# Will this change to a Trainium2 kernel pass its check?

The kernel runs 4 model parts in a row (deberta, vae, musicgen, opt350) on the 8 cores of one Trainium2 chip. It is written with Tile and Bass and kept as a source tree under src/, which a build step joins into one file. The check builds it, runs it in the instruction-level simulator with the race detector on, and compares the outputs with a reference. The source before the change passes.

## The change

~~~diff
--- a/src/deberta/attention.py
+++ b/src/deberta/attention.py
@@ -1,6 +1,7 @@
 from concourse import mybir
 from src.common.gemm import backwards
 from src.deberta.config import HEADS, TOKENS
+from src.deberta.qkv import keep_values, value_pairs
 ALU, ACT = mybir.AluOpType, mybir.ActivationFunctionType
 LOWEST = -3.0e38
 UNITS = 5 * HEADS
@@ -50,6 +51,8 @@
     def turn(self, u):
         if u < UNITS:
             self.pe.after(self.act, self.at["exp"][u])
+        if u == 0:
+            self.pe.after(self.act, max(self.at.pop(("v", 6)), self.at.pop(("v", 7))))
         if u > 0:
             self.pe.after(self.dve, max(self.at["keep_a"].get(u - 1, 0), self.at["send"].get(u - 4, 0)))
         if u < UNITS:
@@ -71,6 +74,14 @@
         self.pe.after(self.dve, self.at["out"][u])
         ps = self.arena.bank_bf(6)[p0:128, 512:640]
         self.at["turn_out"][u] = self.pe.up(self.nc.tensor.transpose(ps, self.d.mix[:, i, c0:c0 + 128 - p0], self.k.consts.eye[:]))
+    def values(self, i, bank):
+        ps = self.arena.bank(bank)[:, 0:384]
+        if ("v", bank) in self.at:
+            self.pe.after(self.act, self.at["v", bank])
+        for out, lhsT, rhs, start, stop in value_pairs(self.d, i, ps):
+            mm = self.nc.tensor.matmul(out, lhsT, rhs, start=start, stop=stop)
+        self.act.after(self.pe, self.pe.up(mm))
+        self.at["v", bank] = self.act.up(keep_values(self.nc.scalar.copy, self.d, i, ps))
     def keep_a(self, u):
         self.dve.after(self.pe, self.at["turn_out"].get(u - 3, self.at["turn_a"][u]))
         if u > 1:
@@ -113,6 +124,11 @@
         live = lambda back: 0 <= n - back < UNITS
         if live(-1):
             self.score(n + 1)
+        if n == 0:
+            self.values(4, 6)
+            self.values(6, 7)
+        if n == 1:
+            self.values(8, 6)
         if live(0):
             self.top(n)
             self.negate(n)
@@ -139,7 +155,8 @@
         s.dve.last(d.mixA, d.mix, d.b, *d.s, *d.pT, *d.win, d.small, psum)
         s.act.last(*d.s, *d.p, *d.pT, d.small, psum)
         s.pool.last(d.small)
-        s.pe.last(*d.qT, *d.kT, *d.p, *d.pT, d.v, d.mix, k.consts.eye, psum)
+        s.pe.last(*d.qT, *d.kT, *d.p, *d.pT, d.v, d.mix, d.xT, d.w_qkv[2], k.consts.eye, psum)
+        s.act.last(d.v)
     send_early()
     with k.sections.open("d_attend_end") as s:
         a.enter(s)
--- a/src/deberta/qkv.py
+++ b/src/deberta/qkv.py
@@ -4,6 +4,13 @@
 from src.deberta.config import DIM, KB, QUERIES, TOKENS
 ALU, ACT = mybir.AluOpType, mybir.ActivationFunctionType
 CHUNKS = ((0, 512), (512, 1024), (1024, 1280))
+def value_pairs(d, i, ps):
+    for j in range(2):
+        for a in range(KB):
+            lhsT = d.xT[:, a, 128 * (i + j):128 * (i + j) + 128]
+            yield ps[:, 192 * j:192 * j + 192], lhsT, d.w_qkv[2][:, a, :], a == 0, a == KB - 1
+def keep_values(copy, d, i, ps):
+    return copy(d.v[:, i:i + 2, :], ps.rearrange("p (n c) -> p n c", c=192))
 class Project:
     def __init__(self, k, d, s):
         self.k, self.d, self.s, self.nc = k, d, s, k.nc
@@ -52,14 +59,8 @@
             d.kT[half][0:rows, c0:c1], ps[0:rows], ACT.Identity, bias=d.b[0:rows, 3 * half + 1:3 * half + 2])
         self.group(c1 - c0, needs, pairs, keep, self.act)
     def values(self, i):
-        d, heads = self.d, lambda t: t.rearrange("p (n c) -> p n c", c=192)
-        def pairs(ps):
-            for j in range(2):
-                for a in range(KB):
-                    lhsT = d.xT[:, a, 128 * (i + j):128 * (i + j) + 128]
-                    yield heads(ps)[:, j, :], lhsT, d.w_qkv[2][:, a, :], a == 0, a == KB - 1
-        keep = lambda ps: self.nc.vector.tensor_copy(d.v[:, i:i + 2, :], heads(ps))
-        self.group(384, [self.kept[i], self.kept[i + 1]], pairs, keep, self.dve)
+        keep = lambda ps: keep_values(self.nc.vector.tensor_copy, self.d, i, ps)
+        self.group(384, [self.kept[i], self.kept[i + 1]], lambda ps: value_pairs(self.d, i, ps), keep, self.dve)
     def queries(self, half, c0, c1, needs):
         d, rows = self.d, 128 - 64 * half
         w = d.w_qkv[0][:, :, 128 * half:128 * half + rows]
@@ -88,9 +89,7 @@
         p.turn(6)
         p.keys(1, 0)
         p.turn(7)
-        p.values(4)
         p.turn(8)
-        p.values(6)
         p.turn(9)
         p.keys(0, 1)
         for steps, n in (p.kept[i] for i in (7, 9)):
@@ -98,7 +97,6 @@
         p.dve.after(p.dve)
         picked = p.pick()
         p.keys(1, 1)
-        p.values(8)
         p.keys(0, 2)
         p.keys(1, 2)
         for half in range(2):
--- a/src/opt350/layer.py
+++ b/src/opt350/layer.py
@@ -1,14 +1,15 @@
 from src.common.exchange import Exchange
 from src.opt350 import tail
-def load(k, o):
-    for n, t in (("k", o.k_past), ("v", o.v_past)):
-        source = k.ins[f"opt350_{n}_past"][:, :, :, :].rearrange("(g i) h (n l) e -> g n i h (l e)", g=2, l=2)
-        k.stream.load(t, *((t[64 * g:64 * g + 64], source[g]) for g in range(2)))
-    k.stream.load(o.w["o"], (o.w["o"][:], k.ins["opt350_w_o"][:, :]))
-    for n in ("q", "k", "v", "up"):
-        k.stream.rows(o.w[n], k.ins["opt350_w_" + n][:, :])
-def load_down(k, o):
-    k.stream.rows(o.w["down"], k.ins["opt350_w_down"][:, :])
+def load(k, o, *names):
+    for n in names:
+        if n in ("k_past", "v_past"):
+            t = getattr(o, n)
+            source = k.ins["opt350_" + n][:, :, :, :].rearrange("(g i) h (n l) e -> g n i h (l e)", g=2, l=2)
+            k.stream.load(t, *((t[64 * g:64 * g + 64], source[g]) for g in range(2)))
+        elif n == "o":
+            k.stream.load(o.w["o"], (o.w["o"][:], k.ins["opt350_w_o"][:, :]))
+        else:
+            k.stream.rows(o.w[n], k.ins["opt350_w_" + n][:, :])
 def run(k, o, prepare_ride, ride):
     flat = [part[:].rearrange("p a t -> p (a t)") for part in o.part]
     with Exchange(k, [o.got[0][:], o.got[1][:], ride[0]], 3) as x:
--- a/src/schedule.py
+++ b/src/schedule.py
@@ -42,10 +42,24 @@
     return Params(k, layer, vectors, PARAMS + 512 * slot, k.side)
 def between(k, m, o):
     musicgen.load(k, m, "down")
-    opt350.load(k, o)
+    opt350.load(k, o, "k_past")
     k.consts.cast()
     for p in (k.vp, k.mp, k.op):
         p.turn(7)
+def beside_vae(k, d, e, m, o):
+    def first():
+        ffn.turn_back(k, d)
+        k.stream.hold(e.norms[0].got[:])
+        opt350.load(k, o, "v_past")
+    def second():
+        embed.keys_of_memory(k, m)
+        k.stream.hold(e.norms[1].got[:])
+        opt350.load(k, o, "q", "k", "v", "o")
+    def third():
+        opt_attention.turn_keys(k, o)
+        k.stream.hold(e.norms[2].got[:])
+        opt350.load(k, o, "up")
+    return first, second, third, lambda: opt350.load(k, o, "down")
 def run(tc, ins, outs):
     with ExitStack() as stack:
         stack.enter_context(tc.manual_schedule())
@@ -73,10 +87,7 @@
         k.mp = params(k, "m", "musicgen_", MUSICGEN_VECTORS, 2)
         k.op = params(k, "o", "opt350_", OPT_VECTORS, 3)
         deberta.feed_forward(k, d, lambda: musicgen.load(k, m, "mem", "co", "up"), lambda: between(k, m, o))
-        vae.run(k, e, d.y0T, lambda: ffn.turn_back(k, d))
-        opt350.load_down(k, o)
-        embed.keys_of_memory(k, m)
-        opt_attention.turn_keys(k, o)
+        vae.run(k, e, d.y0T, beside_vae(k, d, e, m, o))
         only = dict(cond=nc.sync.partition_id() == 0)
         stores = [lambda: deberta.store_output(k, d, only), lambda: vae_attention.store_output(k, e, only)]
         musicgen.run(k, m, e.rows, o.xT, [vae_attention.home(e), deberta.home(d)], stores)
--- a/src/vae/attention.py
+++ b/src/vae/attention.py
@@ -29,7 +29,7 @@
 def keys(k, v):
     nc, g, psum = k.nc, v.norms[2], k.arena.psum
     with k.sections.open("v_keys") as s:
-        keep_warm(k, 6, 18)
+        keep_warm(k, 6, 4)
         done = groupnorm.combine(k, s, v, 2, k.vp.span("g_at", KB), k.vp.span("b_at", KB))
         keep_warm(k, 6, 8)
         ready = []
--- a/src/vae/conv.py
+++ b/src/vae/conv.py
@@ -28,7 +28,7 @@
     gain, bias = (k.vp.span(name + "_r" + str(n + 1), KB) for name in ("g", "b"))
     with k.sections.open(f"v_conv{n}") as s:
         pe, act, dve = s.pe, s.act, s.dve
-        keep_warm(k, 6, 18)
+        keep_warm(k, 6, 18 if n == 0 else 6)
         done = groupnorm.combine(k, s, v, n, gain, bias)
         edges.pick(k, s, v, g)
         act.after(dve, done)
--- a/src/vae/layer.py
+++ b/src/vae/layer.py
@@ -9,18 +9,20 @@
             k.stream.load(w, (w[:], k.ins["vae_w_" + n][:, :, :].rearrange("j (a p) c -> p j a c", p=128)))
         else:
             k.stream.rows(v.w[n], k.ins["vae_w_" + n][:, :])
-def run(k, v, y0T, beside_first):
+def run(k, v, y0T, beside):
     got = [g.got for g in v.norms]
     with Exchange(k, [got[0][:], got[1][:], got[2][:], v.got_k[:], v.got_v[:], v.rows[:]], 6) as x:
         conv.prepare(k, v)
         conv.first_stats(k, v, y0T)
         x.gather(0, got[0][:], v.norms[0].pay[:])
         tables.load(k, tables.SILU)
-        beside_first()
+        beside[0]()
         conv.first(k, v, y0T)
         x.gather(1, got[1][:], v.norms[1].pay[:])
+        beside[1]()
         conv.second(k, v, y0T)
         x.gather(2, got[2][:, :, 0:STATS], v.norms[2].pay[:, 0:STATS])
+        beside[2]()
         attention.keys(k, v)
         x.gather(3, v.got_k[:].rearrange("p r b t -> p r (b t)"), v.kT[:].rearrange("p b t -> p (b t)"), hold=True)
         attention.values(k, v)
@@ -28,4 +30,5 @@
         attention.queries(k, v)
         attention.attend(k, v)
         x.hand_over(5, v.rows[:], v.odd[:])
+        beside[3]()
 
~~~

## Review

The change moves three value products of the deberta projection into the attention section and spreads the opt350 loads across the vae phase. The second half of src/deberta/attention.py holds the step order and the section's last-use declarations that the change edits. In which order do the steps run, and which tiles does the section release on which engine?

~~~text
$ cat -n src/deberta/attention.py | sed -n '81,160p'
81	        if u > 1:
82	            self.act.after(self.pe, self.at["mix"][u - 2])
83	        self.at["keep_b"][u] = self.act.up(self.nc.scalar.copy(self.d.pT[u % 2][:, EARLY:10, :], self.turned(7, 10 - EARLY)))
84	    def mix(self, u):
85	        d, h = self.d, u // 5
86	        self.pe.after(self.dve, self.at["keep_a"][u])
87	        self.pe.after(self.act, self.at["keep_b"][u])
88	        if u > 3:
89	            self.pe.after(self.dve, self.at["out"][u - 4])
90	        for r in range(10):
91	            mm = self.nc.tensor.matmul(self.mixed(u), d.pT[u % 2][:, r, :], d.v[:, r, 64 * h:64 * h + 64], start=r == 0, stop=r == 9)
92	        self.at["mix"][u] = self.pe.up(mm)
93	    def mixed(self, u):
94	        return self.scores(u)[:, TOKENS:TOKENS + 64]
95	    def out(self, u):
96	        d, (h, i) = self.d, divmod(u, 5)
97	        inv = d.small[:, u, 3:4]
98	        self.dve.after(self.act, self.at["exp"][u])
99	        self.dve.up(self.nc.vector.reciprocal(inv, d.small[:, u, 2:3]))
100	        self.dve.after(self.pe, self.at["mix"][u])
101	        self.dve.after(self.dve)
102	        self.at["out"][u] = self.dve.up(self.nc.vector.tensor_scalar(d.mix[:, i, 64 * h:64 * h + 64], self.mixed(u), inv, None, ALU.mult))
103	    def send(self, u):
104	        h, i = divmod(u, 5)
105	        rows = slice(0, 128) if h == 1 else slice(64, 128)
106	        ps = backwards(self.arena.bank_bf(6)[rows, 512:640])
107	        to = (self.d.mixA if h == 1 else self.d.mixB)[rows]
108	        to, q = (to[:, :, 0:16], 16) if i == 0 else (to[:, 2 * i - 2:2 * i, 16:80], 64)
109	        self.dve.after(self.pe, self.at["turn_out"][u])
110	        bias = self.d.b[rows, 2:3] if h == 1 else self.d.b[rows, 5:6]
111	        self.at["send"][u] = self.dve.up(self.nc.vector.tensor_scalar(to, ps.rearrange("p (s q) -> p s q", q=q), bias, None, ALU.add))
112	    def tick(self, n):
113	        live = lambda back: 0 <= n - back < UNITS
114	        if live(-1):
115	            self.score(n + 1)
116	        if live(0):
117	            self.top(n)
118	            self.negate(n)
119	        if live(1):
120	            self.exp(n - 1)
121	        if n >= 2:
122	            self.turn(n - 2)
123	        if live(4):
124	            self.out(n - 4)
125	        if live(2):
126	            self.keep_a(n - 2)
127	            self.keep_b(n - 2)
128	        if live(5) and n >= 10:
129	            self.send(n - 5)
130	        if live(3):
131	            self.mix(n - 3)
132	def attend(k, d, send_early):
133	    a, psum = Attention(k, d), k.arena.psum
134	    with k.sections.open("d_attend") as s:
135	        a.enter(s)
136	        a.score(0)
137	        for n in range(UNITS):
138	            a.tick(n)
139	        s.dve.last(d.mixA, d.mix, d.b, *d.s, *d.pT, *d.win, d.small, psum)
140	        s.act.last(*d.s, *d.p, *d.pT, d.small, psum)
141	        s.pool.last(d.small)
142	        s.pe.last(*d.qT, *d.kT, *d.p, *d.pT, d.v, d.mix, k.consts.eye, psum)
143	    send_early()
144	    with k.sections.open("d_attend_end") as s:
145	        a.enter(s)
146	        for n in range(UNITS, UNITS + 5):
147	            a.tick(n)
148	        s.dve.last(d.mixB, d.mix, d.b, *d.pT, d.small, psum)
149	        s.act.last(d.s[0], d.p[0], *d.pT, d.small, psum)
150	        s.pe.last(*d.p, *d.pT, d.v, d.mix, k.consts.eye, psum)
~~~

The lines showed turn(0) at tick 2 and mix(0) at tick 3, so three act copies of d.v would precede keep_b(0) at line 83. They did not show what enters the schedule around them. In src/schedule.py, in which order do the loads, the sections and the vae run stand, and what does the module import for the new beside_vae?

~~~text
$ cat -n src/schedule.py | sed -n '1,80p'
1	from contextlib import ExitStack
2	from src.common import tables
3	from src.common.arena import Arena
4	from src.common.consts import Consts
5	from src.common.map import PARAMS
6	from src.common.params import Params
7	from src.common.section import Sections
8	from src.common.stream import Stream
9	from src.deberta import ffn
10	from src.deberta import layer as deberta
11	from src.deberta import load as deberta_load
12	from src.deberta.config import VECTORS as DEBERTA_VECTORS
13	from src.deberta.plan import Plan as DebertaPlan
14	from src.musicgen import embed, mlp
15	from src.musicgen import layer as musicgen
16	from src.musicgen.config import VECTORS as MUSICGEN_VECTORS
17	from src.musicgen.plan import Plan as MusicgenPlan
18	from src.opt350 import attention as opt_attention
19	from src.opt350 import layer as opt350
20	from src.opt350.config import VECTORS as OPT_VECTORS
21	from src.opt350.plan import Plan as OptPlan
22	from src.vae import attention as vae_attention
23	from src.vae import edges
24	from src.vae import layer as vae
25	from src.vae.config import VECTORS as VAE_VECTORS
26	from src.vae.plan import Plan as VaePlan
27	class Kernel:
28	    def __init__(self, tc, ins, outs, stack):
29	        self.tc, self.nc, self.ins, self.outs = tc, tc.nc, ins, outs
30	        self.arena = Arena(tc, stack)
31	        self.consts = Consts(self.nc, self.arena, 0)
32	        self.sections = Sections(tc, self.nc)
33	        self.stream = Stream(tc, self.nc.sync, "stream", 8)
34	        self.start = Stream(tc, self.nc.scalar, "start", 2)
35	        self.side = Stream(tc, self.nc.gpsimd, "side", 4)
36	    def read_index(self):
37	        self.parity_v = self.nc.vector.partition_id() % 2
38	        self.rank_g = self.nc.gpsimd.partition_id()
39	        self.parity_g = self.rank_g % 2
40	def params(k, layer, prefix, names, slot):
41	    vectors = [(n, k.ins[prefix + n] if n != "time" else k.ins[prefix + n][0, :]) for n in names]
42	    return Params(k, layer, vectors, PARAMS + 512 * slot, k.side)
43	def between(k, m, o):
44	    musicgen.load(k, m, "down")
45	    opt350.load(k, o)
46	    k.consts.cast()
47	    for p in (k.vp, k.mp, k.op):
48	        p.turn(7)
49	def run(tc, ins, outs):
50	    with ExitStack() as stack:
51	        stack.enter_context(tc.manual_schedule())
52	        k = Kernel(tc, ins, outs, stack)
53	        nc = k.nc
54	        d, e, m, o = DebertaPlan(k.arena), VaePlan(k.arena), MusicgenPlan(k.arena), OptPlan(k.arena)
55	        k.read_index()
56	        k.consts.load_eye(k.start)
57	        deberta_load.first(k, d)
58	        tables.load(k, tables.LN_EXP)
59	        nc.gpsimd.keepalive_nop([nc.gpsimd.lower_ap(d.x[3][:])])
60	        deberta_load.second(k, d)
61	        k.stream.hold(d.win[2][:])
62	        deberta_load.third(k, d)
63	        k.dp = params(k, "d", "deberta_", DEBERTA_VECTORS, 0)
64	        vae.load(k, e, "c1", "c2")
65	        deberta.project_and_mix(k, d)
66	        k.stream.hold(d.gotB[64:128])
67	        vae.load(k, e, *"kvqo")
68	        musicgen.load(k, m, "ck", "cv", "q", "k", "v", "o", "cq")
69	        k.dp.turn(7)
70	        edges.load(k, e)
71	        k.consts.load_rest(k.side)
72	        k.vp = params(k, "v", "vae_", VAE_VECTORS, 1)
73	        k.mp = params(k, "m", "musicgen_", MUSICGEN_VECTORS, 2)
74	        k.op = params(k, "o", "opt350_", OPT_VECTORS, 3)
75	        deberta.feed_forward(k, d, lambda: musicgen.load(k, m, "mem", "co", "up"), lambda: between(k, m, o))
76	        vae.run(k, e, d.y0T, lambda: ffn.turn_back(k, d))
77	        opt350.load_down(k, o)
78	        embed.keys_of_memory(k, m)
79	        opt_attention.turn_keys(k, o)
80	        only = dict(cond=nc.sync.partition_id() == 0)
~~~

The attention lines did not show where d.v, d.xT and d.w_qkv lie. In src/deberta/plan.py, which offsets do these tiles have and which tiles share their bytes?

~~~text
$ cat -n src/deberta/plan.py | sed -n '1,54p'
1	from src.common.arena import BF, F32
2	from src.common.map import DEBERTA_DOWN, DEBERTA_TOKENS, DEBERTA_UP, VAE_WORK
3	from src.deberta.config import HALF, HB, KB, MINE, QUERIES, TOKENS, WINDOW
4	class Plan:
5	    def __init__(self, arena):
6	        at = arena.place
7	        self.w_up = [at(f"d_w_up{i}", [128, KB, 768], BF, DEBERTA_UP + 9_216 * i) for i in range(4)]
8	        self.w_down = [at(f"d_w_down{i}", [128, 6, KB * 128], BF, DEBERTA_DOWN + 9_216 * i) for i in range(4)]
9	        o = DEBERTA_TOKENS
10	        self.xT = at("d_xT", [128, KB, TOKENS], BF, o)
11	        self.x = [at(f"d_x{i}", [128, 2, KB * 128], BF, o + 15_360 + 3_072 * i) for i in range(5)]
12	        self.s = [at(f"d_s{i}", [128, TOKENS], F32, o + 15_360 + 5_120 * i) for i in range(2)]
13	        self.p = [at(f"d_p{i}", [128, TOKENS], BF, o + 25_600 + 2_560 * i) for i in range(2)]
14	        o += 30_720
15	        self.w_qkv = [at(f"d_w_{n}", [128, KB, 192], BF, o + 2_304 * i) for i, n in enumerate("qkv")]
16	        o += 6_912
17	        self.kT = [at(f"d_kT{i}", [128, TOKENS], BF, o + 2_560 * i) for i in range(2)]
18	        o += 5_120
19	        self.qT = [at(f"d_qT{i}", [128, QUERIES], BF, o + 1_280 * i) for i in range(2)]
20	        self.v = at("d_v", [128, TOKENS // 128, 192], BF, o + 2_560)
21	        self.mix = at("d_mix", [128, 5, 192], BF, o + 6_400)
22	        o += 8_320
23	        self.win = [at(f"d_win{h}", [128, WINDOW], BF, o + 4_608 * h) for h in range(3)]
24	        o += 13_824
25	        self.pT = [at(f"d_pT{i}", [128, 10, 128], BF, o + 2_560 * i) for i in range(2)]
26	        self.xqT = at("d_xqT", [128, KB, QUERIES], BF, o)
27	        o += 7_680
28	        self.mixA = at("d_mixA", [128, 8, HALF], BF, o)
29	        self.mixB = at("d_mixB", [128, 8, HALF], BF, o + 1_280)
30	        self.gotA = at("d_gotA", [128, 8, HALF], BF, o + 2_560)
31	        self.gotB = at("d_gotB", [128, 8, HALF], BF, o + 3_840)
32	        o += 5_120
33	        self.small = at("d_small", [128, 15, 4], F32, o)
34	        self.b_rows = at("d_b_rows", [3, 192], BF, o + 256)
35	        self.b = at("d_b", [128, 6], F32, o + 640)
36	        o += 672
37	        self.w_oA = at("d_w_oA", [128, 4, KB * 128], BF, o)
38	        self.w_oB = at("d_w_oB", [128, 2, KB * 128], BF, o + 6_144)
39	        o += 9_216
40	        self.xoT = at("d_xoT", [128, KB, MINE], BF, o)
41	        self.end = o + 1_920
42	        o = DEBERTA_TOKENS
43	        self.z = at("d_z", [128, KB, MINE], F32, o)
44	        self.work = at("d_work", [128, KB, MINE], F32, o + 3_840)
45	        self.x1 = at("d_x1", [128, KB, MINE], F32, o + 7_680)
46	        self.x1b = at("d_x1b", [128, KB, MINE], BF, o + 13_440)
47	        o += 15_360
48	        self.sq = at("d_sq", [128, KB, MINE], BF, o + 10_240)
49	        self.zb = at("d_zb", [128, KB, MINE], BF, o + 12_160)
50	        self.hid = at("d_hid", [128, HB, MINE], BF, o)
51	        self.stat = at("d_stat", [128, MINE], F32, o + 7_680)
52	        self.y0T = at("d_y0T", [128, KB, MINE], BF, o + 8_320)
53	        self.y0 = at("d_y0", [HALF, 2, KB * 128], BF, o)
54	        self.home = at("d_home", [HALF, 8, 2, KB * 128], BF, VAE_WORK)
~~~

The schedule's first line for parameters uses PARAMS from src/common/map.py. Which byte regions does the map name, and where do the opt350 weights likely fall?

~~~text
$ cat -n src/common/map.py | sed -n '1,16p'
1	PARAMS = 5_376
2	EDGES = 7_424
3	VAE_WEIGHTS = 7_936
4	MUSICGEN_WORK = VAE_WEIGHTS
5	OPT_WORK = 33_408
6	DEBERTA_UP = VAE_WEIGHTS + 40_960
7	OPT_WEIGHTS = DEBERTA_UP
8	MUSICGEN_DOWN = OPT_WEIGHTS + 16_384
9	DEBERTA_DOWN = DEBERTA_UP + 36_864
10	VAE_WORK = DEBERTA_DOWN
11	DEBERTA_TOKENS = DEBERTA_DOWN + 36_864
12	OPT_DOWN = DEBERTA_TOKENS
13	OPT_TURNED = DEBERTA_TOKENS + 8_192
14	HOME_1 = DEBERTA_TOKENS + 18_432
15	DEBERTA_HEADS = DEBERTA_TOKENS + 30_720
16	MUSICGEN_WEIGHTS = DEBERTA_HEADS
~~~

The diff splits the opt350 loads by name and delays most of them. In src/opt350/plan.py, at which offsets do k_past, v_past and the weights lie?

~~~text
$ cat -n src/opt350/plan.py | sed -n '1,42p'
1	from src.common.arena import BF, F32
2	from src.common.map import OPT_DOWN, OPT_TURNED, OPT_WEIGHTS, OPT_WORK
3	from src.opt350.config import B, DIM, HB, HID, KB, PAST
4	class Plan:
5	    def __init__(self, arena):
6	        at, o = arena.place, OPT_WEIGHTS
7	        self.w = {n: at(f"o_w_{n}", [128, KB, 128], BF, o + 2_048 * i) for i, n in enumerate("qkv")}
8	        self.w["o"] = at("o_w_o", [128, DIM], BF, o + 6_144)
9	        self.w["up"] = at("o_w_up", [128, KB, HID], BF, o + 8_192)
10	        self.w["down"] = at("o_w_down", [128, HB, DIM], BF, OPT_DOWN)
11	        self.k_past = at("o_k_past", [128, B // 2, 2, 128], BF, o + 24_576)
12	        self.v_past = at("o_v_past", [128, B // 2, 2, 128], BF, o + 30_720)
13	        self.kT = at("o_kT", [128, B // 2, 2, 128], BF, OPT_TURNED)
14	        o = OPT_WORK
15	        self.xT = at("o_xT", [128, KB, B], BF, o)
16	        self.q = at("o_q", [128, B], F32, o + 384)
17	        self.k = at("o_k", [128, B], F32, o + 480)
18	        self.v = at("o_v", [128, B], F32, o + 576)
19	        self.q_two = at("o_q_two", [128, B, 2], F32, o + 672)
20	        self.qk = at("o_qk", [128, B, 2], F32, o + 864)
21	        self.q_diag = at("o_q_diag", [128, B, 2 * B], BF, o + 1_056)
22	        o += 3_360
23	        self.p = at("o_p", [2 * B, PAST + 1], F32, o)
24	        self.p16 = at("o_p16", [2 * B, PAST], BF, o + 544)
25	        self.pT = at("o_pT", [128, 2, 2 * B], BF, o + 1_216 + 6_912)
26	        self.new = at("o_new", [2 * B, B], F32, o + 896)
27	        self.small = at("o_small", [128, 4], F32, o + 992)
28	        self.ones = at("o_ones", [128, 1], F32, o + 1_024)
29	        self.vnew = at("o_vnew", [128, B], F32, o + 1_056)
30	        self.mix = at("o_mix", [128, B], BF, o + 1_152)
31	        self.part = [at(f"o_part{i}", [128, KB, B], BF, o + 1_216 + 384 * i) for i in range(2)]
32	        self.got = [at(f"o_got{i}", [128, 8, KB * B], BF, o + 1_984 + 3_072 * i) for i in range(2)]
33	        o += 8_320
34	        self.z = at("o_z", [128, KB, B], F32, o)
35	        self.work = at("o_work", [128, KB, B], F32, o + 768)
36	        self.x1 = at("o_x1", [128, KB, B], F32, o + 1_536)
37	        self.sq = at("o_sq", [128, KB, B], BF, o + 2_304)
38	        self.zb = at("o_zb", [128, KB, B], BF, OPT_WORK + 2_400)
39	        self.x1b = at("o_x1b", [128, KB, B], BF, o + 2_688)
40	        self.stat = at("o_stat", [128, B], F32, o + 3_072)
41	        self.hid = at("o_hid", [128, HB, B], BF, o + 3_168)
42	        self.y = at("o_y", [B, DIM], BF, OPT_WORK)
~~~

The diff places holds and loads between the vae sections. In src/vae/plan.py, at which offsets do the vae tiles lie, including norms, got, rows and the weights?

~~~text
$ cat -n src/vae/plan.py | sed -n '1,48p'
1	from src.common.arena import BF, F32
2	from src.common.map import EDGES, HOME_1, VAE_WEIGHTS, VAE_WORK
3	from src.vae.config import DIM, KB, MINE, PAY, RUN
4	class Norm:
5	    def __init__(self, at, n, o):
6	        self.pay = at(f"v_pay{n}", [128, PAY], F32, o)
7	        self.got = at(f"v_got{n}", [128, 8, PAY], F32, o + 128)
8	        self.sums = at(f"v_sums{n}", [128, 2 * KB], F32, o + 896)
9	        self.mean = at(f"v_mean{n}", [128, 2, KB], F32, o + 928)
10	        self.t = at(f"v_t{n}", [128, 3, KB], F32, o + 960)
11	        self.a = at(f"v_a{n}", [128, KB], F32, o + 1_024)
12	        self.b = at(f"v_b{n}", [128, KB], F32, o + 1_056)
13	class Plan:
14	    def __init__(self, arena):
15	        at, o = arena.place, VAE_WEIGHTS
16	        self.w_c = [at(f"v_w_c{i}", [128, 3, KB, DIM], BF, o + 12_288 * i) for i in range(2)]
17	        o += 24_576
18	        self.w = {n: at(f"v_w_{n}", [128, KB, DIM], BF, o + 4_096 * i) for i, n in enumerate("qkvo")}
19	        o = VAE_WORK
20	        self.got_k = at("v_got_k", [128, 8, KB, MINE], BF, o)
21	        self.got_v = at("v_got_v", [128, 8, DIM], BF, o + 8_192)
22	        o += 16_384
23	        self.norms = [Norm(at, n, o + 1_088 * n) for n in range(3)]
24	        o += 3_264
25	        self.h = at("v_h", [128, KB, 2, RUN + 2], BF, o)
26	        self.y = at("v_y", [128, KB, MINE], F32, o + 1_056)
27	        self.x1 = at("v_x1", [128, KB, MINE], F32, o + 3_104)
28	        o += 5_152
29	        self.edge = at("v_edge", [128, 4, 32], F32, EDGES)
30	        self.picked = at("v_picked", [128, KB, 4, 32], F32, o)
31	        self.ends = at("v_ends", [128, KB, 4], F32, o + 2_048)
32	        self.valid = at("v_valid", [128, 4], F32, o + 2_112)
33	        self.b_time = at("v_b_time", [128, KB], F32, o + 2_144)
34	        self.top = at("v_top", [128, 4], F32, o + 2_176)
35	        self.q = at("v_q", [128, KB, MINE], BF, o)
36	        self.h3 = at("v_h3", [128, KB, MINE], BF, o + 1_024)
37	        o += 2_208
38	        self.kT = at("v_kT", [128, KB, MINE], BF, o)
39	        self.v = at("v_v", [128, DIM], BF, o + 1_024)
40	        self.junk = at("v_junk", [128, 2, KB, MINE], BF, o + 2_048)
41	        self.p = at("v_p", [128, 8 * MINE], BF, o + 2_048)
42	        self.pT = at("v_pT", [128, 8, MINE], BF, o + 4_096)
43	        self.mix = at("v_mix", [128, KB, MINE], BF, o + 6_144)
44	        self.y1T = at("v_y1T", [128, KB, MINE], BF, o + 7_168)
45	        self.y1 = at("v_y1", [128, DIM], BF, o + 2_048)
46	        self.odd = at("v_odd", [64, DIM], BF, o + 3_072)
47	        self.rows = at("v_rows", [128, DIM], BF, o + 8_192)
48	        self.home = at("v_home", [MINE, 8, DIM], BF, HOME_1)
~~~

The diff runs turn_keys before the vae attention keys. In src/opt350/attention.py, what does turn_keys read, write and wait for, and which banks does it use?

~~~text
$ cat -n src/opt350/attention.py | sed -n '1,80p'
1	import concourse.bass as bass
2	from concourse import mybir
3	from src.common.gemm import accumulate
4	from src.opt350.config import B, KB, PAST, SCALE
5	ALU, ACT = mybir.AluOpType, mybir.ActivationFunctionType
6	def turn_keys(k, o):
7	    nc = k.nc
8	    with k.sections.open("o_keys") as s:
9	        s.pool.up(nc.gpsimd.memset(o.q_diag[:], 0.0))
10	        s.pool.up(nc.gpsimd.memset(o.ones[:], 1.0))
11	        for j in range(3):
12	            ps = k.arena.bank_bf(3 + j).rearrange("p (i l t) -> p i l t", i=4, l=2)
13	            for i in range(4):
14	                for l in range(2):
15	                    for h in range(2):
16	                        block = o.k_past[:, 4 * j + i, h, 64 * l:64 * l + 64]
17	                        mm = nc.tensor.transpose(ps[64 * h:64 * h + 64, i, l, :], block, k.consts.eye[:])
18	            s.act.after(s.pe, s.pe.up(mm))
19	            s.act.up(nc.scalar.copy(o.kT[:, 4 * j:4 * j + 4], ps))
20	        s.pool.last(o.q_diag, o.ones)
21	        s.pe.last(o.k_past, k.consts.eye, k.arena.psum)
22	        s.act.last(o.kT, k.arena.psum)
23	def project(k, s, o):
24	    nc, dve = k.nc, s.dve
25	    for i, n in enumerate("qkv"):
26	        s.pe.up(accumulate(nc, k.arena.bank(1 + i)[:, 0:B], [(o.w[n][:, a, :], o.xT[:, a, :]) for a in range(KB)]))
27	    for i, (n, out) in enumerate((("q", o.q), ("k", o.k), ("v", o.v))):
28	        dve.after(s.pe, s.pe.n - 2 + i)
29	        dve.up(nc.vector.tensor_scalar(out[:], k.arena.bank(1 + i)[:, 0:B], k.op.col("b_" + n), None, ALU.add))
30	    two = lambda t: t[:].unsqueeze(2).to_broadcast([128, B, 2])
31	    head = k.consts.head32.unsqueeze(1).to_broadcast([128, B, 2])
32	    flat = o.q_diag[:].rearrange("p b c -> p (b c)")
33	    diagonal = bass.AP(flat.tensor, flat.offset, [flat.ap[0], [2 * B + 2, B], [1, 2]])
34	    dve.after(dve)
35	    s.pe.after(dve, dve.up(nc.vector.tensor_tensor(diagonal, two(o.q), head, ALU.mult)))
36	    dve.up(nc.vector.tensor_tensor(o.q_two[:], two(o.q), head, ALU.mult))
37	    dve.after(dve)
38	    return dve.up(nc.vector.tensor_tensor(o.qk[:], o.q_two[:], two(o.k), ALU.mult))
39	def attend(k, s, o, multiplied):
40	    nc, bank = k.nc, k.arena.bank
41	    pe, act, dve = s.pe, s.act, s.dve
42	    scores = bank(4)[0:2 * B, 0:PAST + 1]
43	    keys = lambda b: o.kT[:, b % 12, :, 64 * (b // 12):64 * (b // 12) + 64]
44	    out = scores[:, 0:PAST].rearrange("p (l n) -> p l n", l=2)
45	    accumulate(nc, out, [(o.q_diag[:, b, :], keys(b)) for b in range(B)])
46	    pe.after(dve, multiplied)
47	    mm = nc.tensor.matmul(scores[:, PAST:PAST + 1], o.qk[:].rearrange("p b h -> p (b h)"), o.ones[:], start=True, stop=True)
48	    dve.after(pe, pe.up(mm))
49	    top, neg, total, inv = (o.small[0:2 * B, j:j + 1] for j in range(4))
50	    dve.up(nc.vector.tensor_reduce(top, scores, mybir.AxisListType.X, ALU.max))
51	    dve.after(dve)
52	    act.after(dve, dve.up(nc.vector.tensor_scalar(neg, top, -SCALE, None, ALU.mult)))
53	    dve.after(act, act.up(nc.scalar.activation(o.p[:], scores, ACT.Exp, bias=neg, scale=SCALE, accum_out=total)))
54	    dve.up(nc.vector.reciprocal(inv, total))
55	    dve.after(dve)
56	    pe.after(dve, dve.up(nc.vector.tensor_scalar(o.p16[:], o.p[:, 0:PAST], inv, None, ALU.mult)))
57	    ps = k.arena.bank_bf(5)[:, 0:4 * B].rearrange("p (l c) -> p l c", l=2)
58	    for l in range(2):
59	        for g in range(2):
60	            mm = nc.tensor.transpose(ps[64 * g:64 * g + 64, l, :], o.p16[:, 64 * l:64 * l + 64], k.consts.eye[0:2 * B, 0:2 * B])
61	    act.after(pe, pe.up(mm))
62	    kept = act.up(nc.scalar.copy(o.pT[:], ps))
63	    pe.after(dve, dve.up(nc.vector.tensor_scalar(o.new[:], k.consts.same32[0:2 * B, :], o.p[:, PAST:PAST + 1], inv, ALU.mult, ALU.mult)))
64	    new = bank(6)[:, 0:B]
65	    dve.after(pe, pe.up(nc.tensor.matmul(new, k.consts.spread32[0:2 * B, :], o.new[:], start=True, stop=True)))
66	    dve.up(nc.vector.tensor_tensor(o.vnew[:], o.v[:], new, ALU.mult))
67	    pe.after(act, kept)
68	    for i in range(12):
69	        for g in range(2):
70	            b, rows = 12 * g + i, slice(64 * g, 64 * g + 64)
71	            for h in range(2):
72	                out = mixed(k, g)[64 * h:64 * h + 64, i:i + 1]
73	                for l in range(2):
74	                    v = o.v_past[rows, i, h, 64 * l:64 * l + 64]
75	                    mm = nc.tensor.matmul(out, v, o.pT[rows, l, 2 * b + h:2 * b + h + 1], start=l == 0, stop=l == 1)
76	    dve.after(pe, pe.up(mm))
77	    dve.after(dve)
78	    for g in range(2):
79	        cols = slice(12 * g, 12 * g + 12)
80	        dve.up(nc.vector.tensor_tensor(o.mix[:, cols], mixed(k, g), o.vnew[:, cols], ALU.add))
~~~

Hazards named: turn_keys zeroes o.q_diag (OPT_WORK + 1,056) and sets o.ones to 1.0 before v_keys while the vae weights from 32,512 on may be live; hold on an only partly gathered got 2; d.v, PSUM banks 6 and 7. Which weights does the vae attention read and where?

~~~text
$ cat -n src/vae/attention.py | sed -n '1,80p'
1	from concourse import mybir
2	from src.common.warm import keep_warm
3	from src.vae import groupnorm
4	from src.vae.config import KB, MINE, SCALE
5	ALU, ACT = mybir.AluOpType, mybir.ActivationFunctionType
6	def block(m):
7	    return slice(128 * m, 128 * m + 128)
8	def spread_out(k, s, w, h, ready, banks):
9	    for a in range(KB):
10	        if ready:
11	            s.pe.after(*ready[a])
12	        for m in range(KB):
13	            mm = k.nc.tensor.matmul(k.arena.bank(banks[m])[:, 0:MINE], w[:, a, block(m)], h[:, a, :], start=a == 0, stop=a == KB - 1)
14	            if a == KB - 1:
15	                s.pe.up(mm)
16	    return [s.pe.n - KB + 1 + m for m in range(KB)]
17	def keep_biased(k, s, out, banks, bias, at):
18	    steps = []
19	    for m in range(KB):
20	        ps, b = k.arena.bank(banks[m])[:, 0:MINE], k.vp.col(bias, m)
21	        e = s.act if m % 2 == 0 else s.dve
22	        e.after(s.pe, at[m])
23	        if m % 2 == 0:
24	            e.up(k.nc.scalar.activation(out[:, m, :], ps, ACT.Identity, bias=b))
25	        else:
26	            e.up(k.nc.vector.tensor_scalar(out[:, m, :], ps, b, None, ALU.add))
27	        steps.append((e, e.n))
28	    return steps
29	def keys(k, v):
30	    nc, g, psum = k.nc, v.norms[2], k.arena.psum
31	    with k.sections.open("v_keys") as s:
32	        keep_warm(k, 6, 18)
33	        done = groupnorm.combine(k, s, v, 2, k.vp.span("g_at", KB), k.vp.span("b_at", KB))
34	        keep_warm(k, 6, 8)
35	        ready = []
36	        for b in range(KB):
37	            a, c = g.a[:, b:b + 1], g.b[:, b:b + 1]
38	            e = s.act if b % 2 == 0 else s.dve
39	            e.after(s.dve, done)
40	            if b % 2 == 0:
41	                e.up(nc.scalar.activation(v.h3[:, b, :], v.x1[:, b, :], ACT.Identity, bias=c, scale=a))
42	            else:
43	                e.up(nc.vector.tensor_scalar(v.h3[:, b, :], v.x1[:, b, :], a, c, ALU.mult, ALU.add))
44	            ready.append((e, e.n))
45	        at = spread_out(k, s, v.w["k"], v.h3, ready, range(KB))
46	        keep_biased(k, s, v.kT, range(KB), "b_k", at)
47	        s.pe.last(v.w["k"], v.h3, g.sums, k.consts.all32, k.consts.eye, psum)
48	        s.act.last(v.x1, v.h3, g.a, g.b, v.kT, k.vp.cols, psum)
49	        groupnorm.combined(s, g, v.x1, v.h3, v.kT, k.vp.cols, psum)
50	def values(k, v):
51	    nc = k.nc
52	    with k.sections.open("v_values") as s:
53	        for a in range(KB):
54	            mm = nc.tensor.matmul(k.arena.bank(4), v.h3[:, a, :], v.w["v"][:, a, :], start=a == 0, stop=a == KB - 1)
55	        s.act.after(s.pe, s.pe.up(mm))
56	        s.act.up(nc.scalar.copy(v.v[:, 0:256], k.arena.bank(4)[:, 0:256]))
57	        s.act.up(nc.scalar.copy(v.v[:, 256:512], k.arena.bank(4)[:, 256:512]))
58	        s.pe.last(v.h3, v.w["v"], k.arena.psum)
59	        s.act.last(v.v, k.arena.psum)
60	def queries(k, v):
61	    with k.sections.open("v_queries") as s:
62	        at = spread_out(k, s, v.w["q"], v.h3, None, range(KB))
63	        keep_biased(k, s, v.q, range(KB), "b_q", at)
64	        s.pe.up(keep_warm(k, 7, 16))
65	        s.pe.last(v.h3, v.w["q"], k.consts.eye, k.arena.psum)
66	        for e in (s.act, s.dve):
67	            e.last(v.q, k.vp.cols, k.arena.psum)
68	def attend(k, v):
69	    nc, bank, psum = k.nc, k.arena.bank, k.arena.psum
70	    with k.sections.open("v_attend") as s:
71	        pe, act, dve = s.pe, s.act, s.dve
72	        top, neg, total, inv = (v.top[:, j:j + 1] for j in range(4))
73	        for n, t in ((0, top), (1, inv)):
74	            out = bank(5 + n).rearrange("p (r t) -> p r t", t=MINE)
75	            for c in range(KB):
76	                mm = nc.tensor.matmul(out, v.q[:, c, :], v.got_k[:, 4 * n:4 * n + 4, c, :], start=c == 0, stop=c == KB - 1)
77	            dve.after(pe, pe.up(mm))
78	            dve.up(nc.vector.tensor_reduce(t, bank(5 + n), mybir.AxisListType.X, ALU.max))
79	        keep_warm(k, 0, 16)
80	        dve.after(dve)
~~~

The opt350 plan gives q_diag the shape B by 2B in bfloat16. What is B in the config files, so that the byte range can be worked out?

~~~text
$ grep -rnE '^\w+(, \w+)* = ' src
src/opt350/config.py:1:B, DIM, HID, PAST = 24, 1024, 512, 128
src/opt350/config.py:2:KB, HB = DIM // 128, HID // 128
src/opt350/config.py:3:EPS = 1e-5
src/opt350/config.py:4:SCALE = 0.125
src/opt350/config.py:5:VECTORS = ("b_q", "b_k", "b_v", "b_o", "g_a", "b_a", "b_up", "b_down", "g_m", "b_m")
src/opt350/config.py:6:CORES = ("core_a", "core_b", "hbm")
src/opt350/config.py:7:SPEC = {f"opt350_w_{n}": (None, CORES) for n in ("q", "k", "v", "up")}
src/opt350/tail.py:6:ALU, ACT = mybir.AluOpType, mybir.ActivationFunctionType
src/opt350/attention.py:5:ALU, ACT = mybir.AluOpType, mybir.ActivationFunctionType
src/deberta/config.py:1:TOKENS, DIM, HIDDEN = 1280, 768, 3072
src/deberta/config.py:2:KB = DIM // 128
src/deberta/config.py:3:HB = HIDDEN // 128
src/deberta/config.py:4:HEADS, HEAD = 3, 64
src/deberta/config.py:5:MINE = 160
src/deberta/config.py:6:HALF = 80
src/deberta/config.py:7:QUERIES = 640
src/deberta/config.py:8:WINDOW = TOKENS + 1024
src/deberta/config.py:9:EPS = 1e-5
src/deberta/config.py:10:VECTORS = ("b_o", "g_a", "b_a", "b_down", "g_m", "b_m", "b_up")
src/deberta/config.py:11:SPEC = {
src/deberta/attention.py:4:ALU, ACT = mybir.AluOpType, mybir.ActivationFunctionType
src/deberta/attention.py:5:LOWEST = -3.0e38
src/deberta/attention.py:6:UNITS = 5 * HEADS
src/deberta/attention.py:7:EARLY = 3
src/deberta/attention.py:8:STEPS = ("score", "top", "neg", "exp", "turn_a", "turn_b", "keep_a", "keep_b", "mix", "out", "turn_out", "send")
src/deberta/ffn.py:6:ALU, ACT = mybir.AluOpType, mybir.ActivationFunctionType
src/deberta/ffn.py:7:PARTS = ((0, 3), (3, 6))
src/deberta/qkv.py:5:ALU, ACT = mybir.AluOpType, mybir.ActivationFunctionType
src/deberta/qkv.py:6:CHUNKS = ((0, 512), (512, 1024), (1024, 1280))
src/musicgen/config.py:1:T, DIM, MEM = 128, 1024, 768
src/musicgen/config.py:2:KB, MB = DIM // 128, MEM // 128
src/musicgen/config.py:3:HID = 512
src/musicgen/config.py:4:HB = HID // 128
src/musicgen/config.py:5:EPS = 1e-5
src/musicgen/config.py:6:SCALE = 0.125
src/musicgen/config.py:7:TAIL = 24
src/musicgen/config.py:8:VECTORS = ("g_a", "b_a", "g_c", "b_c", "g_m", "b_m")
src/musicgen/config.py:9:CORES = ("core_a", "core_b", "hbm")
src/musicgen/config.py:10:SPEC = {f"musicgen_w_{n}": (None, CORES) for n in ("q", "k", "v", "cq", "ck", "cv", "up")} | {"musicgen_w_down": (CORES, None)}
src/musicgen/mlp.py:7:ALU, ACT = mybir.AluOpType, mybir.ActivationFunctionType
(92 lines in all)
~~~

Schedule line 59 calls keepalive_nop, and turn_keys writes bytes where the vae weights may be live. Where do the libraries treat overlapping addresses?

~~~text
$ grep -rnE 'keepalive_nop|def tile_critical|alloc_sbuf_tensor_at|class .*(Overlap|Stale|Uninit)|uninitial' lib/concourse
(library or docs, not printed)
~~~

Where do the library stubs describe a check for bytes now owned by another tensor?

~~~text
$ grep -rnE 'stale|another tensor|other tensor|overwritten|alias_read|clobbered|tensor that (wrote|last)' lib/concourse/bass_interp_rust.pyi
(library or docs, not printed)
~~~

The grep pointed to lib/concourse/bass_interp_rust.pyi line 462, where unwritten bytes or another tensor's are named. Under which flag and default is such a read an error in the simulator?

~~~text
$ cat -n lib/concourse/bass_interp_rust.pyi | sed -n '446,475p'
(library or docs, not printed)
~~~

The schedule lines showed v.w loaded at src/schedule.py line 67, with no later vae.load. The interpreter stub makes reads of another tensor's bytes raise by default. Does the check report such a read on the vae w k?

## Verdict

1. The change moves three deberta value products into d_attend, spreads the opt350 loads, and calls keys_of_memory and turn_keys inside vae.run.
2. d.v: the act copies precede keep_b(0), for which mix(0) waits (attention.py line 87). Banks 6 and 7: the diff makes turn(0) wait for the copies. xT ends at 15,360, where d.s begins (deberta plan lines 10 to 12). Closed.
3. Heaviest risk: turn_keys zeroes o.q_diag and sets o.ones (opt350/attention.py lines 9, 10). q_diag starts at 33,408 + 1,056 = 34,464 and takes 24 x 48 x 2 = 2,304 bytes, to 36,768. The vae weights q, k, v, o start at 7,936 + 24,576 = 32,512, placed 4,096 bytes apart: w q ends at 36,608, w k runs to 40,704. q_diag covers part of w q and 160 bytes of w k; ones, at 33,408 + 3,360 + 1,024 = 37,792, lies in w k.
4. Before, turn_keys followed vae.run (schedule.py lines 76 to 79), after those weights' last use. Now beside[2] runs it before v_keys (vae/attention.py line 45) and v_queries (line 62). The schedule lines show no later vae.load. By default the simulator raises when a read finds bytes that another tensor wrote last.
5. Open, not weighed higher: hold on an only partly gathered got 2; the deferred weight loads.
6. v_keys likely fails first, reading w k.

Forecast: bad read.

## The check

~~~text
tile_stack_deberta_vae_musicgen_opt350.py: 41 modules, 1858 lines
E   concourse.bass_interp.WorkerFailure: Worker process crashed during simulation: 1 (exit code 1), 2 (exit code 1), 3 (exit code 1), 4 (exit code 1), 5 (exit code 1), 6 (exit code 1), 8 (exit code 1)
E   Worker 1 raised RuntimeError: Attempt to read data for sbuf tensor timed_kernel/v_w_k_158 (id: 69) accessed memory that's potentially conflicting with
E     - timed_kernel/o_q_diag_258 (debug: Some(OpDebugInfo(OpDebugInfoData { op_name: None, tensorizer_id: None, filename: Some("tile_stack_deberta_vae_musicgen_opt350.py"), lineno: Some(62), bass_funcname: Some("common_arena__Arena.place"), kernel_name: Some("test_tile_stack_deberta_vae_musicgen_opt350:timed_kernel"), 
E    [len(self.mem_ids) = 198]
E   caused by RuntimeError: in instruction I-2692: OpDebugInfo(OpDebugInfoData { op_name: None, tensorizer_id: None, filename: Some("tile_stack_deberta_vae_musicgen_opt350.py"), lineno: Some(1472), bass_funcname: Some("vae_attention__spread_out"), kernel_name: Some("test_tile_stack_deberta_vae_musicgen_opt350:timed_kernel"), 
E   (The other workers' errors are in this exception's `raised`, and on stderr.)
1 failed
~~~

## Finding the cause

The check answered yes: worker 1 read v_w_k where o_q_diag conflicted, in spread_out. Whether other workers show a second conflict, for instance at the holds, is not in the printed part. Which accesses and tensors do the errors in check.log name?

~~~text
$ grep -rnE 'raised|potentially conflicting|uninitialized|^E? +- timed_kernel' check.log
34:RuntimeError: Attempt to read data for sbuf tensor timed_kernel/v_w_k_158 (id: 69) accessed memory that's potentially conflicting with
54:RuntimeError: Attempt to read data for sbuf tensor timed_kernel/v_w_k_158 (id: 69) accessed memory that's potentially conflicting with
74:RuntimeError: Attempt to read data for sbuf tensor timed_kernel/v_w_k_158 (id: 69) accessed memory that's potentially conflicting with
94:RuntimeError: Attempt to read data for sbuf tensor timed_kernel/v_w_k_158 (id: 69) accessed memory that's potentially conflicting with
114:RuntimeError: Attempt to read data for sbuf tensor timed_kernel/v_w_k_158 (id: 69) accessed memory that's potentially conflicting with
134:RuntimeError: Attempt to read data for sbuf tensor timed_kernel/v_w_k_158 (id: 69) accessed memory that's potentially conflicting with
154:RuntimeError: Attempt to read data for sbuf tensor timed_kernel/v_w_k_158 (id: 69) accessed memory that's potentially conflicting with
171:E   Worker 1 raised RuntimeError: Attempt to read data for sbuf tensor timed_kernel/v_w_k_158 (id: 69) accessed memory that's potentially conflicting with
172:E     - timed_kernel/o_q_diag_258 (debug: Some(OpDebugInfo(OpDebugInfoData { op_name: None, tensorizer_id: None, filename: Some("tile_stack_deberta_vae_musicgen_opt350.py"), lineno: Some(62), bass_funcname: Some("common_arena__Arena.place"), kernel_name: Some("test_tile_stack_debe
175:E   (The other workers' errors are in this exception's `raised`, and on stderr.)
~~~

The message names o_q_diag, set by the memset in turn_keys. A likely cure is to set q_diag and ones after vae.run while the key turns stay early. Which sections does src/opt350/tail.py open, and on which engines do they use q_diag?

~~~text
$ cat -n src/opt350/tail.py | sed -n '1,70p'
1	from concourse import mybir
2	from src.common.gemm import accumulate, fold_senders
3	from src.common.norm import normalize
4	from src.opt350 import attention
5	from src.opt350.config import B, EPS, HB, KB
6	ALU, ACT = mybir.AluOpType, mybir.ActivationFunctionType
7	def block(a):
8	    return slice(128 * a, 128 * a + 128)
9	def parts(k, s, o, n, pairs, x):
10	    ps = k.arena.bank(0)[:, 0:KB * B].rearrange("p (a t) -> p a t", t=B)
11	    for a in range(KB):
12	        mm = accumulate(k.nc, ps[:, a, :], pairs(a))
13	    s.dve.after(s.pe, s.pe.up(mm))
14	    s.dve.up(k.nc.vector.scalar_tensor_tensor(o.part[n][:], x[:], 0.125, ps, ALU.mult, ALU.add))
15	def wide(columns):
16	    return columns.unsqueeze(2).to_broadcast([128, KB, B])
17	def whole(k, s, o, n, bias, gain, shift):
18	    nc, dve = k.nc, s.dve
19	    ps = k.arena.bank(1)[:, 0:KB * B]
20	    dve.after(s.pe, fold_senders(k, s, ps, o.got[n]))
21	    total = lambda out: nc.vector.tensor_tensor(out[:], ps.rearrange("p (a t) -> p a t", t=B), wide(k.op.span(bias, KB)), ALU.add)
22	    step = dve, dve.up(total(o.zb))
23	    dve.up(total(o.z))
24	    dve.after(dve)
25	    normalize(k, s, o.z, o.zb, o.work, o.sq, o.stat[:], (2, 3), EPS, [step] * KB, ((0, KB),))
26	    dve.after(dve)
27	    dve.up(nc.vector.tensor_tensor(o.work[:], o.work[:], wide(k.op.span(gain, KB)), ALU.mult))
28	    dve.after(dve)
29	def mix(k, o):
30	    with k.sections.open("o_mix") as s:
31	        attention.attend(k, s, o, attention.project(k, s, o))
32	        s.pe.after(s.dve)
33	        parts(k, s, o, 0, lambda a: [(o.w["o"][:, block(a)], o.mix[:])], o.xT)
34	        s.pe.last(*(o.w[n] for n in "qkvo"), o.xT, o.q_diag, o.kT, o.qk, o.ones, o.p16, o.new, o.v_past, o.pT, o.mix, k.consts.eye, k.consts.all32, k.arena.psum)
35	        s.act.last(o.p, o.small, o.pT, k.arena.psum)
36	        s.dve.last(o.q, o.k, o.v, o.q_two, o.qk, o.q_diag, o.small, o.p, o.p16, o.new, o.vnew, o.mix, o.xT, o.part[0], k.op.cols, k.consts.all32, k.arena.psum)
37	def ffn(k, o):
38	    nc = k.nc
39	    with k.sections.open("o_ffn") as s:
40	        pe, act, dve = s.pe, s.act, s.dve
41	        whole(k, s, o, 0, "b_o", "g_a", "b_a")
42	        pe.after(dve, dve.up(nc.vector.tensor_tensor(o.x1b[:], o.work[:], wide(k.op.span("b_a", KB)), ALU.add)))
43	        dve.up(nc.vector.tensor_tensor(o.x1[:], o.work[:], wide(k.op.span("b_a", KB)), ALU.add))
44	        for b in range(HB):
45	            ps = k.arena.bank(4 + b)[:, 0:B]
46	            act.after(pe, pe.up(accumulate(nc, ps, [(o.w["up"][:, a, block(b)], o.x1b[:, a, :]) for a in range(KB)])))
47	            act.up(nc.scalar.activation(o.hid[:, b, :], ps, ACT.Relu, bias=k.op.col("b_up", b)))
48	        pe.after(act)
49	        dve.after(dve)
50	        parts(k, s, o, 1, lambda a: [(o.w["down"][:, b, block(a)], o.hid[:, b, :]) for b in range(HB)], o.x1)
51	        s.pe.last(o.w["up"], o.w["down"], o.x1b, o.hid, o.got[0], o.zb, o.sq, k.consts.eye, k.consts.ones, k.arena.psum)
52	        s.act.last(o.work, o.sq, o.stat, o.hid, k.op.cols, k.arena.psum)
53	        s.dve.last(o.z, o.zb, o.work, o.stat, o.x1, o.x1b, o.part[1], k.op.cols, k.arena.psum)
54	def result(k, o):
55	    nc = k.nc
56	    with k.sections.open("o_result") as s:
57	        pe, act, dve = s.pe, s.act, s.dve
58	        whole(k, s, o, 1, "b_down", "g_m", "b_m")
59	        pe.after(dve, dve.up(nc.vector.tensor_tensor(o.x1b[:], o.work[:], wide(k.op.span("b_m", KB)), ALU.add)))
60	        for half, e in ((0, act), (1, dve)):
61	            ps = k.arena.bank_bf(4 + half)[0:B, 0:512]
62	            for a in range(4):
63	                mm = nc.tensor.transpose(ps[:, block(a)], o.x1b[:, 4 * half + a, :], k.consts.eye[:])
64	            e.after(pe, pe.up(mm))
65	            copy = nc.scalar.copy if half == 0 else nc.vector.tensor_copy
66	            e.up(copy(o.y[:, 512 * half:512 * half + 512], ps))
67	        s.pe.last(o.x1b, o.got[1], o.zb, o.sq, k.consts.eye, k.consts.ones, k.arena.psum)
68	        s.act.last(o.work, o.sq, o.stat, o.y, k.arena.psum)
69	        s.dve.last(o.z, o.zb, o.work, o.stat, o.x1b, o.y, k.op.cols, k.arena.psum)
70	    nc.sync.dma_start(out=k.outs[3][:, :], in_=o.y[:])
~~~

The diff removes the three calls that stood after vae.run in src/schedule.py and leaves the rest of run after the vae phase. Where can a short section stand between vae.run and musicgen.run in the changed file?

~~~text
$ cat -n src/schedule.py | sed -n '43,96p'
43	def between(k, m, o):
44	    musicgen.load(k, m, "down")
45	    opt350.load(k, o, "k_past")
46	    k.consts.cast()
47	    for p in (k.vp, k.mp, k.op):
48	        p.turn(7)
49	def beside_vae(k, d, e, m, o):
50	    def first():
51	        ffn.turn_back(k, d)
52	        k.stream.hold(e.norms[0].got[:])
53	        opt350.load(k, o, "v_past")
54	    def second():
55	        embed.keys_of_memory(k, m)
56	        k.stream.hold(e.norms[1].got[:])
57	        opt350.load(k, o, "q", "k", "v", "o")
58	    def third():
59	        opt_attention.turn_keys(k, o)
60	        k.stream.hold(e.norms[2].got[:])
61	        opt350.load(k, o, "up")
62	    return first, second, third, lambda: opt350.load(k, o, "down")
63	def run(tc, ins, outs):
64	    with ExitStack() as stack:
65	        stack.enter_context(tc.manual_schedule())
66	        k = Kernel(tc, ins, outs, stack)
67	        nc = k.nc
68	        d, e, m, o = DebertaPlan(k.arena), VaePlan(k.arena), MusicgenPlan(k.arena), OptPlan(k.arena)
69	        k.read_index()
70	        k.consts.load_eye(k.start)
71	        deberta_load.first(k, d)
72	        tables.load(k, tables.LN_EXP)
73	        nc.gpsimd.keepalive_nop([nc.gpsimd.lower_ap(d.x[3][:])])
74	        deberta_load.second(k, d)
75	        k.stream.hold(d.win[2][:])
76	        deberta_load.third(k, d)
77	        k.dp = params(k, "d", "deberta_", DEBERTA_VECTORS, 0)
78	        vae.load(k, e, "c1", "c2")
79	        deberta.project_and_mix(k, d)
80	        k.stream.hold(d.gotB[64:128])
81	        vae.load(k, e, *"kvqo")
82	        musicgen.load(k, m, "ck", "cv", "q", "k", "v", "o", "cq")
83	        k.dp.turn(7)
84	        edges.load(k, e)
85	        k.consts.load_rest(k.side)
86	        k.vp = params(k, "v", "vae_", VAE_VECTORS, 1)
87	        k.mp = params(k, "m", "musicgen_", MUSICGEN_VECTORS, 2)
88	        k.op = params(k, "o", "opt350_", OPT_VECTORS, 3)
89	        deberta.feed_forward(k, d, lambda: musicgen.load(k, m, "mem", "co", "up"), lambda: between(k, m, o))
90	        vae.run(k, e, d.y0T, beside_vae(k, d, e, m, o))
91	        only = dict(cond=nc.sync.partition_id() == 0)
92	        stores = [lambda: deberta.store_output(k, d, only), lambda: vae_attention.store_output(k, e, only)]
93	        musicgen.run(k, m, e.rows, o.xT, [vae_attention.home(e), deberta.home(d)], stores)
94	        ride = m.y2[:], m.y2_mine[:], "R p c -> S (R p) c"
95	        opt350.run(k, o, lambda: mlp.fold_rows(k, m), ride)
96	        musicgen.store_output(k, m)
~~~

The opt350 plan and the map put o.kT in the deberta token region. Which lines of src/ open a section?

~~~text
$ grep -rnE 'sections\.open|with Exchange|pool\.(up|after|last)' src
src/opt350/tail.py:30:    with k.sections.open("o_mix") as s:
src/opt350/tail.py:39:    with k.sections.open("o_ffn") as s:
src/opt350/tail.py:56:    with k.sections.open("o_result") as s:
src/opt350/layer.py:15:    with Exchange(k, [o.got[0][:], o.got[1][:], ride[0]], 3) as x:
src/opt350/attention.py:8:    with k.sections.open("o_keys") as s:
src/opt350/attention.py:9:        s.pool.up(nc.gpsimd.memset(o.q_diag[:], 0.0))
src/opt350/attention.py:10:        s.pool.up(nc.gpsimd.memset(o.ones[:], 1.0))
src/opt350/attention.py:20:        s.pool.last(o.q_diag, o.ones)
src/deberta/layer.py:15:    with Exchange(k, [out for out, _ in outs], 2) as x:
src/deberta/attention.py:40:        self.pool.after(self.dve, self.at["top"][u])
src/deberta/attention.py:41:        self.at["neg"][u] = self.pool.up(self.nc.gpsimd.tensor_scalar(small[:, u, 1:2], small[:, u, 0:1], -1.0, None, ALU.mult))
src/deberta/attention.py:150:    with k.sections.open("d_attend") as s:
src/deberta/attention.py:157:        s.pool.last(d.small)
src/deberta/attention.py:161:    with k.sections.open("d_attend_end") as s:
src/deberta/ffn.py:24:    with k.sections.open("d_out") as s:
src/deberta/ffn.py:49:    with k.sections.open("d_up") as s:
src/deberta/ffn.py:65:    with k.sections.open("d_down") as s:
src/deberta/ffn.py:79:    with k.sections.open("d_turn_back") as s:
src/deberta/qkv.py:79:    with k.sections.open("d_project") as s:
src/musicgen/layer.py:10:    with Exchange(k, [m.got[0][:], m.got[1][:], m.got_tail[:], m.got_rows[:], *(h[0] for h in homes)], 4 + len(homes)) as x:
src/musicgen/mlp.py:12:    with k.sections.open("m_mlp") as s:
src/musicgen/mlp.py:44:    with k.sections.open("m_parts") as s:
src/musicgen/mlp.py:54:    with k.sections.open("m_fold") as s:
src/musicgen/mlp.py:63:    with k.sections.open("m_tail") as s:
src/musicgen/attention.py:66:    with k.sections.open("m_self") as s:
src/musicgen/attention.py:71:            s.pool.up(nc.gpsimd.tensor_copy(m.x[:, 512 * half:512 * half + 512], source[:]))
src/musicgen/attention.py:72:        s.pool.last(source, m.x)
src/musicgen/attention.py:78:    with k.sections.open("m_cross") as s:
src/musicgen/embed.py:5:    with k.sections.open("m_memory") as s:
src/vae/edges.py:22:    s.pool.up(k.nc.gpsimd.tensor_copy(out, src[:, :, :, 0:RUN:RUN - 1]))
src/vae/edges.py:29:        s.pool.up(nc.gpsimd.tensor_tensor(out, words, mask, ALU.mult))
src/vae/layer.py:14:    with Exchange(k, [got[0][:], got[1][:], got[2][:], v.got_k[:], v.got_v[:], v.rows[:]], 6) as x:
src/vae/conv.py:14:    with k.sections.open("v_stats") as s:
src/vae/conv.py:21:        s.pool.last(y0T, g.pay)
src/vae/conv.py:29:    with k.sections.open(f"v_conv{n}") as s:
src/vae/conv.py:59:        s.pool.last(g.got, v.edge, v.picked)
src/vae/conv.py:70:        s.pool.after(s.act)
src/vae/conv.py:72:        s.pool.last(v.y, g.pay)
src/vae/attention.py:31:    with k.sections.open("v_keys") as s:
src/vae/attention.py:52:    with k.sections.open("v_values") as s:
(42 lines in all)
~~~

All seven errors in check.log name v_w_k, the printed line of worker 1 sets it against o_q_diag, and no error names a hold. Does moving both memsets behind vae.run, as ordinary GpSimd instructions, make the check pass while the key turns stay early?

The message names a read of v_w_k, in spread_out of src/vae/attention.py, that finds bytes last written as o_q_diag. The first memset of turn_keys (src/opt350/attention.py line 9) writes q_diag at bytes 34,464 to 36,768, over the end of w q (32,512 to 36,608) and the first 160 bytes of w k (36,608 to 40,704); the second writes ones inside w k. The change calls turn_keys in third() of src/schedule.py line 59, which beside[2] in src/vae/layer.py runs before attention.keys; formerly it followed vae.run. The memset was the last write to those bytes of w k, so v_keys meets zeros there. The key turns themselves write o.kT, which lies elsewhere.

~~~diff
--- a/src/opt350/attention.py
+++ b/src/opt350/attention.py
@@ -3,11 +3,12 @@
 from src.common.gemm import accumulate
 from src.opt350.config import B, KB, PAST, SCALE
 ALU, ACT = mybir.AluOpType, mybir.ActivationFunctionType
+def fill(k, o):
+    k.nc.gpsimd.memset(o.q_diag[:], 0.0)
+    k.nc.gpsimd.memset(o.ones[:], 1.0)
 def turn_keys(k, o):
     nc = k.nc
     with k.sections.open("o_keys") as s:
-        s.pool.up(nc.gpsimd.memset(o.q_diag[:], 0.0))
-        s.pool.up(nc.gpsimd.memset(o.ones[:], 1.0))
         for j in range(3):
             ps = k.arena.bank_bf(3 + j).rearrange("p (i l t) -> p i l t", i=4, l=2)
             for i in range(4):
@@ -17,7 +18,6 @@
                         mm = nc.tensor.transpose(ps[64 * h:64 * h + 64, i, l, :], block, k.consts.eye[:])
             s.act.after(s.pe, s.pe.up(mm))
             s.act.up(nc.scalar.copy(o.kT[:, 4 * j:4 * j + 4], ps))
-        s.pool.last(o.q_diag, o.ones)
         s.pe.last(o.k_past, k.consts.eye, k.arena.psum)
         s.act.last(o.kT, k.arena.psum)
 def project(k, s, o):
--- a/src/schedule.py
+++ b/src/schedule.py
@@ -88,6 +88,7 @@
         k.op = params(k, "o", "opt350_", OPT_VECTORS, 3)
         deberta.feed_forward(k, d, lambda: musicgen.load(k, m, "mem", "co", "up"), lambda: between(k, m, o))
         vae.run(k, e, d.y0T, beside_vae(k, d, e, m, o))
+        opt_attention.fill(k, o)
         only = dict(cond=nc.sync.partition_id() == 0)
         stores = [lambda: deberta.store_output(k, d, only), lambda: vae_attention.store_output(k, e, only)]
         musicgen.run(k, m, e.rows, o.xT, [vae_attention.home(e), deberta.home(d)], stores)
~~~

The check likely passes: q_diag and ones are written after the last vae use of w q and w k, and o_mix still finds them filled. The least certain point is the hold on the partly gathered got 2, which the failing run likely had passed before it read w k.

~~~text
tile_stack_deberta_vae_musicgen_opt350.py: 41 modules, 1859 lines
Relative error of output 0 in the simulator: 2.821e-03
Relative error of output 1 in the simulator: 3.690e-03
Relative error of output 2 in the simulator: 4.603e-03
Relative error of output 3 in the simulator: 8.626e-03
1 passed
~~~

The fix was run again with one part left out at a time (lines of the changed kernel):
- src/opt350/attention.py:6: needed; without it: 
- src/opt350/attention.py:9: needed; without it: E   concourse.bass_interp.WorkerFailure: Worker process crashed during simulation: 1 (exit code 1), 2 (exit code 1), 3 (exit code 1), 4 (exit code 1), 5 (exit code 1), 6 (exit code 1), 7 (exit code 1)
- src/opt350/attention.py:20: needed; without it: E   AssertionError: nothing counted yet
- src/schedule.py:91: needed; without it: E   concourse.bass_interp.WorkerFailure: Worker process crashed during simulation: 1 (exit code 1), 2 (exit code 1), 3 (exit code 1), 4 (exit code 1), 5 (exit code 1), 6 (exit code 1), 7 (exit code 1)

## Why

In the changed kernel, third() in src/schedule.py called turn_keys before attention.keys in src/vae/attention.py. Its memset of o_q_diag wrote bytes 34,464 to 36,768, which include the end of w q and the first 160 bytes of w k, and no later vae.load refilled them. The run stopped in spread_out, where a read of v_w_k met bytes in conflict with o_q_diag. With both memsets moved behind vae.run and the key turns left early, the check passed. The memset of o.ones, which also lies in w k, moved with that of o_q_diag, so the runs do not isolate its share. In these runs, filling o.q_diag and o.ones before v_keys read w k failed, while filling them after vae.run held, as it did in the source before the change.

Read before the verdict: src/deberta/attention.py:81-160, src/schedule.py:1-80, src/deberta/plan.py:1-54, src/common/map.py:1-16, src/opt350/plan.py:1-42, src/vae/plan.py:1-48, src/opt350/attention.py:1-80, src/vae/attention.py:1-80, lib/concourse/bass_interp_rust.pyi:446-475.
